# Will this change to a Trainium2 kernel pass its check?

The kernel runs 3 model parts in a row (w2v, aftf, olmo1) on the 8 cores of one Trainium2 chip. It is written with Tile and Bass and kept as a source tree under src/, which a build step joins into one file. The check builds it, runs it in the instruction-level simulator with the race detector on, and compares the outputs with a reference. The source before the change passes.

## The change

~~~diff
--- a/src/w2v/attend.py
+++ b/src/w2v/attend.py
@@ -8,26 +8,26 @@
 from src.w2v.qkv import Heads, Projection
 ENTER = [
     *(("C", 0), ("X", 0), ("N", 0, "p"), ("W", 0), ("C", 1), ("X", 1), ("N", 1, "a"), ("C", 2), ("X", 2), ("T", 0), ("C", 3), ("N", 2, "p"), ("X", 3)),
-    *(("T", 1), ("C", 4), ("B", 0, 2), ("W", 1), ("X", 4), ("Q", 0, 0, 0), ("N", 3, "p"), ("C", 5), ("Q", 0, 0, 1), ("K", 0, 0, 0), ("N", 4, "d")),
-    *(("K", 0, 0, 1), ("C", 6), ("T", 2), ("X", 5, 6), ("T", 3), ("W", 2), ("B", 2, 3), ("C", 7), ("V", 0, 0, 0), ("V", 0, 0, 1), ("T", 4), ("N", 5, "p")),
-    *(("N", 6, "d"), ("C", 8), ("L", 8), ("A",), ("X", 7, 8), ("Q", 0, 1, 0), ("C", 9), ("X", 9), ("Q", 0, 1, 1), ("N", 7, "p"), ("T", 6), ("K", 0, 1, 0)),
-    *(("K", 0, 1, 1), ("N", 9, "d"), ("T", 5), ("N", 8, "p"), ("T", 7)),
+    *(("T", 1), ("C", 4), ("W", 1), ("X", 4), ("T", 2), ("B", 0, 2), ("Q", 0, 0, 0), ("N", 3, "p"), ("C", 5), ("Q", 0, 0, 1), ("K", 0, 0, 0), ("N", 4, "d")),
+    *(("K", 0, 0, 1), ("C", 6), ("X", 5, 6), ("T", 3), ("T", 4), ("W", 2), ("B", 2, 3), ("C", 7), ("V", 0, 0, 0), ("V", 0, 0, 1), ("N", 5, "p"), ("N", 6, "d")),
+    *(("Q", 0, 1, 0), ("Q", 0, 1, 1), ("C", 8), ("L", 8), ("A",), ("X", 7, 8), ("K", 0, 1, 0), ("N", 7, "p"), ("K", 0, 1, 1), ("C", 9), ("X", 9), ("T", 6)),
+    *(("N", 9, "d"), ("T", 5), ("N", 8, "p")),
 ]
+M = ("M",)
 PROJECT = [
-    *(("M",), ("M",), ("V", 0, 1, 0), ("M",), ("M",), ("T", 8), ("M",), ("Q", 1, 0, 0), ("M",), ("M",), ("Q", 1, 0, 1), ("M",), ("M",), ("K", 1, 0, 0)),
-    *(("R", 0, 0), ("M",), ("M",), ("K", 1, 0, 1), ("E", 0, 0, 0), ("M",), ("M",), ("V", 0, 1, 1), ("M",), ("M",), ("T", 9), ("L", 2), ("E", 0, 0, 1)),
-    *(("M",), ("M",), ("V", 1, 0, 0), ("M",), ("M",), ("E", 0, 0, 2), ("Q", 1, 1, 0), ("M",), ("E", 0, 0, 3), ("Q", 1, 1, 1), ("K", 1, 1, 0), ("R", 0, 1)),
-    *(("E", 0, 0, 4), ("K", 1, 1, 1), ("V", 1, 0, 1)),
+    *(M, M, ("T", 7), M, M, ("T", 8), M, M, ("T", 9), ("L", 2), M, M, ("Q", 1, 0, 0), ("R", 0, 0), M, ("Q", 1, 0, 1), M, ("Z", 0, 0), M, ("K", 1, 0, 0), M),
+    *(("E", 0, 0, 0), M, ("K", 1, 0, 1), M, ("E", 0, 0, 1), M, ("V", 0, 1, 0), M, ("E", 0, 0, 2), M, ("V", 0, 1, 1), M, ("E", 0, 0, 3), M, ("Q", 1, 1, 0), M),
+    *(("Q", 1, 1, 1), ("R", 0, 1), ("E", 0, 0, 4), ("K", 1, 1, 0), ("Z", 0, 1), ("K", 1, 1, 1)),
 ]
 MIX_FIRST = [
-    *(("M",), ("M",), ("S", 0, 0), ("E", 0, 1, 0), ("M",), ("M",), ("M",), ("M",), ("S", 0, 1), ("E", 0, 1, 1), ("M",), ("M",), ("M",), ("M",)),
-    *(("V", 1, 1, 0), ("E", 0, 1, 2), ("F", 0, 0), ("M",), ("M",), ("V", 1, 1, 1), ("E", 0, 1, 3), ("F", 0, 1), ("R", 1, 0), ("M",), ("M",)),
-    *(("M",), ("M",), ("E", 0, 1, 4), ("M",), ("M",), ("S", 0, 2), ("E", 1, 0, 0), ("M",), ("M",)),
+    *(("E", 0, 1, 0), ("V", 1, 0, 0), M, M, ("V", 1, 0, 1), ("E", 0, 1, 1), M, M, ("S", 0, 0), M, M, ("E", 0, 1, 2), M, M, ("F", 0, 0), ("S", 0, 1), M, M),
+    *(("E", 0, 1, 3), M, M, ("R", 1, 0), ("V", 1, 1, 0), M, ("F", 0, 1), M, ("E", 0, 1, 4), ("Z", 1, 0), M, M, ("V", 1, 1, 1), M, M, ("S", 0, 2), ("E", 1, 0, 0)),
+    *(M, M),
 ]
 MIX_SECOND = [
-    *(("R", 1, 1), ("F", 0, 2), ("S", 0, 3), ("E", 1, 0, 1), ("F", 0, 3), ("S", 0, 4), ("E", 1, 0, 2), ("E", 1, 0, 3), ("F", 0, 4), ("E", 1, 0, 4)),
-    *(("E", 1, 1, 0), ("E", 1, 1, 1), ("S", 1, 0), ("E", 1, 1, 2), ("S", 1, 1), ("E", 1, 1, 3), ("F", 1, 0), ("S", 1, 2), ("E", 1, 1, 4), ("F", 1, 1)),
-    *(("F", 1, 2), ("S", 1, 3), ("S", 1, 4), ("F", 1, 3), ("F", 1, 4)),
+    *(("E", 1, 0, 1), ("R", 1, 1), ("F", 0, 2), ("S", 0, 3), ("E", 1, 0, 2), ("Z", 1, 1), ("F", 0, 3), ("S", 0, 4), ("E", 1, 0, 3), ("F", 0, 4)),
+    *(("E", 1, 0, 4), ("E", 1, 1, 0), ("E", 1, 1, 1), ("S", 1, 0), ("E", 1, 1, 2), ("S", 1, 1), ("F", 1, 0), ("E", 1, 1, 3), ("S", 1, 2), ("F", 1, 1)),
+    *(("E", 1, 1, 4), ("F", 1, 2), ("S", 1, 3), ("S", 1, 4), ("F", 1, 3), ("F", 1, 4)),
 ]
 def attend(env, more_loads, own):
     tables.switch(env, tables.LOGEXP)
@@ -57,7 +57,8 @@
         "K": lambda *at: proj.queries_or_keys(1, *at),
         "V": proj.values,
         "M": maxima.step,
-        "R": maxima.rows,
+        "R": maxima.turn,
+        "Z": maxima.place,
         "E": mixing.exponentials,
         "S": mixing.sums,
         "F": mixing.turn,
@@ -67,6 +68,7 @@
             steps[kind](*at)
     follow(ENTER)
     follow(PROJECT)
+    proj.last_bank()
     maxima.more_banks()
     follow(MIX_FIRST)
     mixing.more_banks()
--- a/src/w2v/maxima.py
+++ b/src/w2v/maxima.py
@@ -2,27 +2,28 @@
 from src.w2v.config import CHUNKS, E, HALF, HEADS, SEG, SEG_TILES, SEGS
 class Maxima:
     def __init__(self, env, space, heads):
-        self.env, self.heads = env, heads
+        self.env, self.heads, self.turned = env, heads, {}
         self.part = [space.tile([P, SEG_TILES, HEADS, 2], F32, f"max_part{s}") for s in range(SEGS)]
         self.minus = space.tile([P, SEG_TILES, P], BF16, "max_minus")
         self.ps = env.arena.banks((6, 7), [P, HALF], F32, "max_ps")
         env.nc.gpsimd.memset(self.minus[:], 0.0)
         self.units = [(s, i, c, h) for s in range(SEGS) for i in range(SEG_TILES) for c in range(2) for h in range(HEADS)]
     def more_banks(self):
-        self.ps = self.env.arena.banks((2, 3, 6, 7), [P, HALF], F32, "max_ps")
+        self.ps = self.env.arena.banks((6, 7, 2), [P, HALF], F32, "max_ps")
     def step(self):
         nc, (s, i, c, h) = self.env.nc, self.units.pop(0)
         ps, row, col = self.ps(), s * SEG + i * P, s * SEG + c * HALF
         nc.tensor.matmul(ps[:], self.heads.q[:, h, row : row + P], self.heads.k[:, h, col : col + HALF], start=True, stop=True)
         nc.vector.tensor_reduce(self.part[s][:, i, 1 - h, c : c + 1], ps[:], axis=AX.X, op=ALU.max)
-    def rows(self, s, c):
+    def turn(self, s, c):
         nc, (first, last) = self.env.nc, CHUNKS[s][c]
         nc.vector.tensor_reduce(self.minus[:, first:last, ::E], self.part[s][:, first:last], axis=AX.X, op=ALU.max, negate=True)
-        ps = self.env.arena.bank(5, [P, last - first, P], BF16, "max_turn")
+        ps = self.turned[s, c] = self.env.arena.bank(5, [P, last - first, P], BF16, "max_turn")
         for i in range(first, last):
             nc.tensor.transpose(ps[:, i - first, :], self.minus[:, i, :], self.env.consts.identity[:])
-        flat, cols = ps[:].rearrange("p t c -> p (t c)"), slice(s * SEG + first * P, s * SEG + last * P)
-        for h, copy in enumerate((nc.scalar.copy, nc.vector.tensor_copy)):
+    def place(self, s, c):
+        (first, last), flat = CHUNKS[s][c], self.turned.pop((s, c))[:].rearrange("p t c -> p (t c)")
+        for h in range(HEADS):
             o = self.heads.other(h)
-            copy(self.heads.q[o, h, cols], flat[o, :])
+            self.env.nc.vector.tensor_copy(self.heads.q[o, h, s * SEG + first * P : s * SEG + last * P], flat[o, :])
 
--- a/src/w2v/qkv.py
+++ b/src/w2v/qkv.py
@@ -1,7 +1,7 @@
 from src.common.base import ACT, ALU, BANK, BF16, F32, KT, P
 from src.common.stream import fetch, row_runs
 from src.w2v.config import CHUNKS, E, HEADS, SEG_TILES, TILES, TOKENS
-HOW = {(0, 0, 0): "act", (0, 0, 1): "pool", (0, 1, 0): "pool", (0, 1, 1): "pool", (1, 0, 0): "act", (1, 0, 1): "dve", (1, 1, 0): "act", (1, 1, 1): "dve"}
+HOW = {(0, 0, 0): "act", (0, 0, 1): "pool", (0, 1, 0): "pool", (0, 1, 1): "pool", (1, 0, 0): "act", (1, 0, 1): "act", (1, 1, 0): "act", (1, 1, 1): "dve"}
 class Heads:
     def __init__(self, env, space):
         nc = env.nc
@@ -40,6 +40,8 @@
         fetch(env, sems(), self.rows, biases, env.nc.scalar)
     def load(self, j, sem):
         fetch(self.env, sem, self.raw[j], [(self.raw[j][:], row_runs(self.env.ins[f"w2v_w_{'qkv'[j]}"]))])
+    def last_bank(self):
+        self.vps = self.env.arena.banks((3,), [P, BANK // P, P], F32, "v_ps")
     def gained(self, j):
         g = self.gain[:].unsqueeze(2).broadcast_to([P, KT, P])
         self.env.nc.gpsimd.tensor_tensor(self.w[j][:], self.raw[j][:], g, ALU.mult)
@@ -75,11 +77,12 @@
             nc.gpsimd.tensor_copy(dst[own(1), 1, cols], dst[own(1), 0, cols])
             nc.gpsimd.memset(dst[self.heads.extra(0), 0, cols], 0.0)
             return
-        nc.scalar.activation(dst[own(0), 0, cols], ps[own(0), :n], ACT.Identity, bias=bias[own(0), :])
-        if how == "act":
-            nc.scalar.activation(dst[own(1), 1, cols], ps[own(1), :n], ACT.Identity, bias=bias[own(1), :])
-        else:
-            nc.vector.tensor_scalar(dst[own(1), 1, cols], ps[own(1), :n], bias[own(1), :], None, ALU.add)
+        for h in range(HEADS):
+            to, src, b = dst[own(h), h, cols], ps[own(h), :n], bias[own(h), :]
+            if how == "act":
+                nc.scalar.activation(to, src, ACT.Identity, bias=b)
+            else:
+                nc.vector.tensor_scalar(to, src, b, None, ALU.add)
     def values(self, s, c, half):
         nc, heads = self.env.nc, self.heads
         first, last = (s * SEG_TILES + t for t in CHUNKS[s][c])
~~~

## Review

Nothing has been printed yet beyond the change itself, which reorders the step lists in attend.py, splits maxima.rows into turn and place, and moves banks. The question for this look is how attend.py before the change orders its steps and which phases follow one another.

~~~text
$ cat -n src/w2v/attend.py | sed -n '1,80p'
1	from src.common import tables
2	from src.common.base import BF16, CORES, P
3	from src.common.warm import warm
4	from src.w2v.config import OWN
5	from src.w2v.entry import Entry
6	from src.w2v.maxima import Maxima
7	from src.w2v.mixing import Mixing
8	from src.w2v.qkv import Heads, Projection
9	ENTER = [
10	    *(("C", 0), ("X", 0), ("N", 0, "p"), ("W", 0), ("C", 1), ("X", 1), ("N", 1, "a"), ("C", 2), ("X", 2), ("T", 0), ("C", 3), ("N", 2, "p"), ("X", 3)),
11	    *(("T", 1), ("C", 4), ("B", 0, 2), ("W", 1), ("X", 4), ("Q", 0, 0, 0), ("N", 3, "p"), ("C", 5), ("Q", 0, 0, 1), ("K", 0, 0, 0), ("N", 4, "d")),
12	    *(("K", 0, 0, 1), ("C", 6), ("T", 2), ("X", 5, 6), ("T", 3), ("W", 2), ("B", 2, 3), ("C", 7), ("V", 0, 0, 0), ("V", 0, 0, 1), ("T", 4), ("N", 5, "p")),
13	    *(("N", 6, "d"), ("C", 8), ("L", 8), ("A",), ("X", 7, 8), ("Q", 0, 1, 0), ("C", 9), ("X", 9), ("Q", 0, 1, 1), ("N", 7, "p"), ("T", 6), ("K", 0, 1, 0)),
14	    *(("K", 0, 1, 1), ("N", 9, "d"), ("T", 5), ("N", 8, "p"), ("T", 7)),
15	]
16	PROJECT = [
17	    *(("M",), ("M",), ("V", 0, 1, 0), ("M",), ("M",), ("T", 8), ("M",), ("Q", 1, 0, 0), ("M",), ("M",), ("Q", 1, 0, 1), ("M",), ("M",), ("K", 1, 0, 0)),
18	    *(("R", 0, 0), ("M",), ("M",), ("K", 1, 0, 1), ("E", 0, 0, 0), ("M",), ("M",), ("V", 0, 1, 1), ("M",), ("M",), ("T", 9), ("L", 2), ("E", 0, 0, 1)),
19	    *(("M",), ("M",), ("V", 1, 0, 0), ("M",), ("M",), ("E", 0, 0, 2), ("Q", 1, 1, 0), ("M",), ("E", 0, 0, 3), ("Q", 1, 1, 1), ("K", 1, 1, 0), ("R", 0, 1)),
20	    *(("E", 0, 0, 4), ("K", 1, 1, 1), ("V", 1, 0, 1)),
21	]
22	MIX_FIRST = [
23	    *(("M",), ("M",), ("S", 0, 0), ("E", 0, 1, 0), ("M",), ("M",), ("M",), ("M",), ("S", 0, 1), ("E", 0, 1, 1), ("M",), ("M",), ("M",), ("M",)),
24	    *(("V", 1, 1, 0), ("E", 0, 1, 2), ("F", 0, 0), ("M",), ("M",), ("V", 1, 1, 1), ("E", 0, 1, 3), ("F", 0, 1), ("R", 1, 0), ("M",), ("M",)),
25	    *(("M",), ("M",), ("E", 0, 1, 4), ("M",), ("M",), ("S", 0, 2), ("E", 1, 0, 0), ("M",), ("M",)),
26	]
27	MIX_SECOND = [
28	    *(("R", 1, 1), ("F", 0, 2), ("S", 0, 3), ("E", 1, 0, 1), ("F", 0, 3), ("S", 0, 4), ("E", 1, 0, 2), ("E", 1, 0, 3), ("F", 0, 4), ("E", 1, 0, 4)),
29	    *(("E", 1, 1, 0), ("E", 1, 1, 1), ("S", 1, 0), ("E", 1, 1, 2), ("S", 1, 1), ("E", 1, 1, 3), ("F", 1, 0), ("S", 1, 2), ("E", 1, 1, 4), ("F", 1, 1)),
30	    *(("F", 1, 2), ("S", 1, 3), ("S", 1, 4), ("F", 1, 3), ("F", 1, 4)),
31	]
32	def attend(env, more_loads, own):
33	    tables.switch(env, tables.LOGEXP)
34	    work, ring = env.arena.space("work"), env.arena.space("ring", skip=env.arena.base_of_slot(8))
35	    entry = Entry(env, ring)
36	    warm(env, 7, 9.0)
37	    heads = Heads(env, work)
38	    proj = Projection(env, ring, entry.h, heads)
39	    sems = [env.stream.lend() for _ in range(14)]
40	    for kind in "xxxqxxkxvxx":
41	        entry.load(sems.pop()) if kind == "x" else proj.load("qkv".index(kind), sems.pop())
42	    proj.load_vectors(sems.pop)
43	    mix = work.tile([P, CORES, OWN], BF16, "mix")
44	    maxima = Maxima(env, work, heads)
45	    mixing = Mixing(env, work, ring, heads, proj.bias[:, 2:3], mix)
46	    norms = dict(d=env.nc.vector, p=env.nc.gpsimd, a=env.nc.scalar)
47	    steps = {
48	        "C": entry.statistics,
49	        "X": entry.columns_of,
50	        "N": lambda t, e: entry.norm(t, norms[e]),
51	        "A": more_loads,
52	        "W": proj.gained,
53	        "B": proj.biases,
54	        "L": lambda n: env.stream.more(n, entry.stats.last),
55	        "T": entry.turn,
56	        "Q": lambda *at: proj.queries_or_keys(0, *at),
57	        "K": lambda *at: proj.queries_or_keys(1, *at),
58	        "V": proj.values,
59	        "M": maxima.step,
60	        "R": maxima.rows,
61	        "E": mixing.exponentials,
62	        "S": mixing.sums,
63	        "F": mixing.turn,
64	    }
65	    def follow(names):
66	        for kind, *at in names:
67	            steps[kind](*at)
68	    follow(ENTER)
69	    follow(PROJECT)
70	    maxima.more_banks()
71	    follow(MIX_FIRST)
72	    mixing.more_banks()
73	    follow(MIX_SECOND)
74	    env.links.scatter([(own[:], mix[:])], "R p S a -> S p R a")
~~~

That look gave the order: ENTER, PROJECT, maxima.more_banks, MIX_FIRST, mixing.more_banks, MIX_SECOND at lines 68-73, with the tiles made before at lines 35-45. The attend.py lines 32-74 named maxima and mixing as owners of PSUM banks, without showing their bank numbers. The question for this look is which banks, SBUF tiles and engines mixing.py uses for the exponentials, sums and turns, and which data those steps read.

~~~text
$ cat -n src/w2v/mixing.py | sed -n '1,80p'
1	from src.common.base import ACT, ALU, BANK, BF16, CORES, F32, P
2	from src.w2v.config import CHUNKS, E, HEADS, SCALE, SEG, SEG_TILES, SEGS, TAIL
3	class Mixing:
4	    def __init__(self, env, space, wide_space, heads, bias, mix):
5	        self.env, self.heads, self.bias, self.mix = env, heads, bias, mix
6	        (first, second), (third, last) = CHUNKS
7	        assert first[1] - first[0] == last[1] - last[0]
8	        width = lambda chunk: [P, SEG_TILES, HEADS, (chunk[1] - chunk[0]) * P]
9	        turn = space.turns(1, width(first), BF16, "exp_narrow")
10	        wide = [wide_space.tile(width(chunk), BF16, f"exp_wide{s}") for s, chunk in enumerate((second, third))]
11	        self.ex = [[turn(), wide[0]], [wide[1], turn()]]
12	        self.rec = space.turns(2, [P, HEADS], F32, "mix_rec")
13	        self.rows = space.turns(2, [P, HEADS, E], BF16, "mix_rows")
14	        self.ps = env.arena.banks((0,), [P, HEADS, BANK], F32, "exp_ps")
15	        self.sum = env.arena.banks((4,), [P, HEADS, E + 1], F32, "mix_ps")
16	        self.turn_ps = env.arena.banks((5,), [P, P], BF16, "mix_turn")
17	        self.open = {}
18	    def exponentials(self, s, c, j):
19	        nc, heads, ps = self.env.nc, self.heads, self.ps()
20	        a, b = (s * SEG + t * P for t in CHUNKS[s][c])
21	        key = s * SEG + j * P
22	        for h in range(HEADS):
23	            nc.tensor.matmul(ps[:, h, : b - a], heads.k[:, h, key : key + P], heads.q[:, h, a:b], start=True, stop=True)
24	        nc.scalar.activation(self.ex[s][c][:, j], ps[:, :, : b - a], ACT.Exp, scale=SCALE)
25	    def more_banks(self):
26	        self.ps = self.env.arena.banks((2, 0), [P, HEADS, BANK], F32, "exp_ps")
27	        self.sum = self.env.arena.banks((4, 6), [P, HEADS, E + 1], F32, "mix_ps")
28	        self.turn_ps = self.env.arena.banks((5, 7), [P, P], BF16, "mix_turn")
29	    def sums(self, s, i):
30	        nc = self.env.nc
31	        c = next(c for c, (a, b) in enumerate(CHUNKS[s]) if a <= i < b)
32	        at, ps = (i - CHUNKS[s][c][0]) * P, self.sum()
33	        for h in range(HEADS):
34	            for j in range(SEG_TILES):
35	                v = self.heads.v[:, s * SEG_TILES + j, h, :]
36	                nc.tensor.matmul(ps[:, h, :], self.ex[s][c][:, j, h, at : at + P], v, start=j == 0, stop=j == SEG_TILES - 1)
37	        rec, rows = self.rec(), self.rows()
38	        self.open[s, i] = rows
39	        nc.vector.reciprocal(rec[:], ps[:, :, E])
40	        nc.vector.tensor_tensor(rows[:], ps[:, :, 0:E], rec[:].unsqueeze(2).broadcast_to([P, HEADS, E]), ALU.mult)
41	    def turn(self, s, i):
42	        nc, rows, tp = self.env.nc, self.open.pop((s, i)), self.turn_ps()
43	        nc.tensor.transpose(tp[:], rows[:].rearrange("p h e -> p (h e)"), self.env.consts.identity[:])
44	        t = s * SEG_TILES + i
45	        if t < CORES:
46	            dst = self.mix[:, t, TAIL:].rearrange("p (two t) -> p two t", two=2)
47	            src = tp[:].rearrange("p (t two) -> p two t", two=2)
48	        else:
49	            first = (t - CORES) * (P // TAIL)
50	            dst = self.mix[:, first : first + P // TAIL, 0:TAIL]
51	            src = tp[:].rearrange("p (o t) -> p o t", t=TAIL)
52	        nc.scalar.activation(dst, src, ACT.Identity, bias=self.bias)
~~~

The attend.py lines showed calls of env.arena.space and base_of_slot but not the definition of the arena. The question for this grep is where the functions for banks, bank and space are defined.

~~~text
$ grep -rnE 'arena|def banks|def bank\b|def space|\.banks\(|\.bank\(' src
src/olmo1/plan.py:14:        self.space = self.env.arena.space("work")
src/olmo1/finish.py:12:    ps = env.arena.bank(4 + t, [P, OUT], F32, "share_ps")
src/olmo1/glu.py:9:        self.sides = [[env.arena.bank(2 * side + i, [P, TOKENS], F32, f"glu_ps{side}{i}") for i in range(2)] for side in range(2)]
src/olmo1/glu.py:64:        return [self.env.arena.bank(4 * (1 - t) + c, [P, BANK], F32, "down_ps") for c in range(WIDTH // BANK)]
src/schedule.py:3:from src.common.arena import SIDE, SLOTS, Arena
src/schedule.py:17:    env.arena = Arena(stack, tc)
src/schedule.py:18:    env.hold = env.arena.space("hold")
src/schedule.py:22:    env.stream = Stream(env, env.arena.space("ring").turns(SLOTS, [P, SLOT], BF16, "slot"))
src/schedule.py:29:            side = env.arena.space("lands", skip=SIDE)
src/common/norm.py:39:        self.stat = lambda what: env.arena.bank(bank, [P, self.n], F32, f"{name}_{what}")
src/common/norm.py:72:    ps = env.arena.bank(bank, [P, tiles], F32, f"{name}_ps")
src/common/warm.py:5:    ps = env.arena.bank(bank, [P, BANK], F32, "warm_ps")
src/common/arena.py:14:        self.sbuf = stack.enter_context(tc.sbuf_pool(name="arena", bufs=1))
src/common/arena.py:23:    def space(self, zone, skip=0, size=None):
src/common/arena.py:27:    def bank(self, number, shape, dtype, name):
src/common/arena.py:30:    def banks(self, numbers, shape, dtype, name):
src/common/arena.py:31:        return Turns(lambda i: self.bank(numbers[i % len(numbers)], shape, dtype, name))
src/common/arena.py:39:    def __init__(self, arena, zone, at, end):
src/common/arena.py:40:        self.arena, self.zone, self.at, self.end = arena, zone, at, end
src/common/arena.py:47:        return self.arena.sbuf.tile(shape, dtype, name=name, offset=self._take(shape, dtype))
src/common/arena.py:50:        return Turns(lambda i: self.arena.sbuf.tile(shape, dtype, name=name, offset=places[i % n]))
src/common/arena.py:55:        return Space(self.arena, self.zone, at, self.at)
src/common/arena.py:57:        return Space(self.arena, self.zone, self.at, self.end)
src/common/stream.py:1:from src.common.arena import SLOTS
src/common/mlp.py:21:        self.ups = [env.arena.bank(b, [P, n], F32, f"{name}_up{b}") for b in banks]
src/common/lands.py:6:        space = env.arena.space("lands")
src/common/lands.py:14:        nc, space = env.nc, env.arena.space("lands")
src/common/lands.py:25:        space = env.arena.space("lands")
src/common/project.py:6:        self.held = [env.arena.bank(b, [P, self.per, n], F32, f"{name}{i}") for i, b in enumerate(numbers)]
src/common/rows.py:4:    ps = env.arena.bank(bank, [tokens, KT, P], BF16, f"{name}_ps")
src/common/rows.py:12:    ps = env.arena.bank(bank, [P, KT, tokens], BF16, f"{name}_ps")
src/common/columns.py:21:        ps = env.arena.bank(bank, [P, total], BF16, f"turn_{group}")
src/common/env.py:9:    arena: Any = None
src/aftf/near.py:22:            ps = self.env.arena.bank(3 + r % 2, [P, TILES, P], BF16, "near_turn")
src/aftf/mlp.py:9:        work = env.arena.space("work")
src/aftf/mlp.py:11:        self.ups = [env.arena.bank(i, [P, TOKENS], F32, f"aftf_up_ps{i}") for i in range(HID_TILES)]
src/aftf/mlp.py:33:        banks = [env.arena.bank(b, [P, TOKENS], F32, f"aftf_down_ps{b}") for b in (4, 5, 6)]
src/aftf/mlp.py:54:        nc, ps, first = self.env.nc, self.env.arena.bank(4, [P, 2, KT // 2 * OWN], F32, "aftf_sum_ps"), None
src/aftf/features.py:19:        ps = self.env.arena.bank(bank, [P, TOKENS], F32, f"aftf_proj{j}")
src/aftf/features.py:41:        ps = self.env.arena.bank(bank, [P, TILES, P], BF16, f"{name}_turn")
(58 lines in all)
~~~

The grep placed the arena in src/common/arena.py. In the new lists F (0, 1) stands between R (1, 0) and Z (1, 0), and both max_turn and mix_turn name bank 5. The question is how bank places a tile and what it does with an older live tile.

~~~text
$ cat -n src/common/arena.py | sed -n '1,75p'
1	from math import prod
2	from concourse import mybir
3	from src.common.base import KIB
4	SLOT_BYTES = 8 * KIB
5	SLOTS = 17
6	ZONES = dict(hold=11 * KIB, lands=24 * KIB + 512, work=36 * KIB, ring=SLOTS * SLOT_BYTES)
7	SIDE = 12 * KIB
8	LIMIT = 207 * KIB + 768
9	ALIGN = 32
10	BANK_BYTES = 2 * KIB
11	class Arena:
12	    def __init__(self, stack, tc):
13	        assert sum(ZONES.values()) <= LIMIT, sum(ZONES.values())
14	        self.sbuf = stack.enter_context(tc.sbuf_pool(name="arena", bufs=1))
15	        self.psum = stack.enter_context(tc.psum_pool(name="banks", bufs=1))
16	        self.base, at = {}, 0
17	        for name, size in ZONES.items():
18	            self.base[name] = at
19	            at += size
20	    @staticmethod
21	    def base_of_slot(n):
22	        return n * SLOT_BYTES
23	    def space(self, zone, skip=0, size=None):
24	        end = self.base[zone] + (ZONES[zone] if size is None else skip + size)
25	        assert end <= self.base[zone] + ZONES[zone]
26	        return Space(self, zone, self.base[zone] + skip, end)
27	    def bank(self, number, shape, dtype, name):
28	        assert number * BANK_BYTES + prod(shape[1:]) * mybir.dt.size(dtype) <= 8 * BANK_BYTES
29	        return self.psum.tile(shape, dtype, name=name, offset=number * BANK_BYTES)
30	    def banks(self, numbers, shape, dtype, name):
31	        return Turns(lambda i: self.bank(numbers[i % len(numbers)], shape, dtype, name))
32	class Turns:
33	    def __init__(self, make):
34	        self.make, self.count = make, 0
35	    def __call__(self):
36	        self.count += 1
37	        return self.make(self.count - 1)
38	class Space:
39	    def __init__(self, arena, zone, at, end):
40	        self.arena, self.zone, self.at, self.end = arena, zone, at, end
41	    def _take(self, shape, dtype):
42	        at, size = self.at, prod(shape[1:]) * mybir.dt.size(dtype)
43	        self.at += -(-size // ALIGN) * ALIGN
44	        assert self.at <= self.end, f"{self.zone}: {self.at - self.end} bytes too many"
45	        return at
46	    def tile(self, shape, dtype, name):
47	        return self.arena.sbuf.tile(shape, dtype, name=name, offset=self._take(shape, dtype))
48	    def turns(self, n, shape, dtype, name):
49	        places = [self._take(shape, dtype) for _ in range(n)]
50	        return Turns(lambda i: self.arena.sbuf.tile(shape, dtype, name=name, offset=places[i % n]))
51	    def sub(self, size):
52	        at = self.at
53	        self.at += -(-size // ALIGN) * ALIGN
54	        assert self.at <= self.end
55	        return Space(self.arena, self.zone, at, self.at)
56	    def over(self):
57	        return Space(self.arena, self.zone, self.at, self.end)
~~~

The answer is that bank, arena.py lines 27-29, passes a fixed offset of number times BANK_BYTES to psum.tile and checks no liveness itself. The question for this grep is which files in docs describe a pool tile placed with an offset.

~~~text
$ grep -rnE 'offset=|stale|implicit(ly)? release|overlapping tile|still (live|in use)|released (tile|before)|use.after' docs
(library or docs, not printed)
~~~

The grep in docs pointed to programming-models/02-tile.md lines 48-65 on tiles with offsets. The question is what happens when an older tile is used after an overlapping tile was written.

~~~text
$ cat -n docs/trainium-docs/programming-models/02-tile.md | sed -n '26,100p'
(library or docs, not printed)
~~~

The page answered that the first write of a tile placed with an offset waits for the last use of overlapping tiles written before it, so F (0, 1) writing bank 5 would wait for Z (1, 0), which comes later in the source. The question is whether src/ keeps source order per engine or lets the scheduler reorder.

~~~text
$ grep -rnE 'manual_schedule|TileContext|priority|no_reorder|in_order|sched|tile_critical|declare_|reuse_waits|add_manual_dep' src
src/main.py:1:from src import schedule
src/main.py:6:    schedule.run(tc, ins, outs)
src/schedule.py:19:    stack.enter_context(tc.manual_schedule(engines={ENG.PE, ENG.SP, ENG.Activation, ENG.DVE}))
src/common/section.py:14:    with env.tc.tile_critical(name=name, done=done):
src/common/stream.py:16:    with env.tc.tile_critical(name="fetch", done={(sem, 16 * len(transfers)): [tile]}):
src/common/order.py:8:        env.tc.add_manual_dep(raw, earlier.ins.name, WAIT, reason="order of the kernel")
src/common/order.py:12:        env.tc.add_manual_dep(later.ins, earlier.ins.name, ORDER, reason="order of the kernel")
~~~

The answer is schedule.py line 19: a manual schedule for PE, SP, Activation and DVE, so their source order likely holds. In the new list an M stands between F (0, 1) and Z (1, 0). The question is where that page tells how manual_schedule keeps the order of each engine and where a cycle is reported.

~~~text
$ grep -rnE 'manual_schedule|Deadlock detected|last use' docs/trainium-docs/programming-models
(library or docs, not printed)
~~~

The grep pointed to programming-models/02-tile.md lines 184-206, where listed engines issue in written order and a slot freed only later on the same engine stops the compile. The question is what the whole section says of slots and cycles that run through several engines.

~~~text
$ cat -n docs/trainium-docs/programming-models/02-tile.md | sed -n '182,216p'
(library or docs, not printed)
~~~

The section answered that PE, Activation and DVE issue in written order, and that a pool slot freed only behind its waiter on the same engine stops the compile. A cycle over two engines was not spelled out. The question is what CHUNKS and SEG_TILES in config.py are, which decide the sizes of max_turn and the M counts.

~~~text
$ cat -n src/w2v/config.py | sed -n '1,40p'
1	from src.common.base import P
2	TOKENS = 1280
3	TILES = TOKENS // P
4	SEG = 640
5	SEGS = TOKENS // SEG
6	SEG_TILES = SEG // P
7	E = 64
8	HEADS = 2
9	SCALE = 0.125
10	EPS = 1e-5
11	CHUNKS = (((0, 2), (2, 5)), ((0, 3), (3, 5)))
12	HALF = SEG // 2
13	TAIL, EVEN, ODD = 32, 64, 64
14	OWN = TAIL + EVEN + ODD
15	REST = slice(0, TAIL + EVEN)
16	NEXT = slice(TAIL + EVEN, OWN)
17	HEAD_ROWS = 1024
18	FULL = 2
19	VECTORS = ["w2v_b_o", "w2v_g_m", "w2v_b_m", "w2v_b_up", "w2v_b_down"]
~~~

The printed lines answered: CHUNKS gives max_turn, one tile in bank 5, three blocks of P columns at (1, 0). The lines read so far did not show the present maxima.py, only its diff. The question for this read is whether the printed source of maxima.py matches that diff, with the units popped in order and a DVE reduce behind each M matmul.

~~~text
$ cat -n src/w2v/maxima.py | sed -n '1,40p'
1	from src.common.base import ALU, AX, BF16, F32, P
2	from src.w2v.config import CHUNKS, E, HALF, HEADS, SEG, SEG_TILES, SEGS
3	class Maxima:
4	    def __init__(self, env, space, heads):
5	        self.env, self.heads = env, heads
6	        self.part = [space.tile([P, SEG_TILES, HEADS, 2], F32, f"max_part{s}") for s in range(SEGS)]
7	        self.minus = space.tile([P, SEG_TILES, P], BF16, "max_minus")
8	        self.ps = env.arena.banks((6, 7), [P, HALF], F32, "max_ps")
9	        env.nc.gpsimd.memset(self.minus[:], 0.0)
10	        self.units = [(s, i, c, h) for s in range(SEGS) for i in range(SEG_TILES) for c in range(2) for h in range(HEADS)]
11	    def more_banks(self):
12	        self.ps = self.env.arena.banks((2, 3, 6, 7), [P, HALF], F32, "max_ps")
13	    def step(self):
14	        nc, (s, i, c, h) = self.env.nc, self.units.pop(0)
15	        ps, row, col = self.ps(), s * SEG + i * P, s * SEG + c * HALF
16	        nc.tensor.matmul(ps[:], self.heads.q[:, h, row : row + P], self.heads.k[:, h, col : col + HALF], start=True, stop=True)
17	        nc.vector.tensor_reduce(self.part[s][:, i, 1 - h, c : c + 1], ps[:], axis=AX.X, op=ALU.max)
18	    def rows(self, s, c):
19	        nc, (first, last) = self.env.nc, CHUNKS[s][c]
20	        nc.vector.tensor_reduce(self.minus[:, first:last, ::E], self.part[s][:, first:last], axis=AX.X, op=ALU.max, negate=True)
21	        ps = self.env.arena.bank(5, [P, last - first, P], BF16, "max_turn")
22	        for i in range(first, last):
23	            nc.tensor.transpose(ps[:, i - first, :], self.minus[:, i, :], self.env.consts.identity[:])
24	        flat, cols = ps[:].rearrange("p t c -> p (t c)"), slice(s * SEG + first * P, s * SEG + last * P)
25	        for h, copy in enumerate((nc.scalar.copy, nc.vector.tensor_copy)):
26	            o = self.heads.other(h)
27	            copy(self.heads.q[o, h, cols], flat[o, :])
~~~

The printed lines answered: M sends a PE matmul and a DVE reduce. The written order closes a cycle over PE and DVE through bank 5. The question for the check is whether the build reports that cycle.

## Verdict

1. The change splits maxima.rows (maxima.py lines 18-27) into turn and place. Before, max_turn in bank 5 was written and copied out within one step, so no other tile of bank 5 came between.
2. Mixing.turn takes mix_turn from bank 5 (mixing.py lines 16 and 42). The new MIX_FIRST runs R (1, 0), V, M, F (0, 1), M, E (0, 1, 4), Z (1, 0).
3. According to 02-tile.md, the first write of a tile placed with an offset waits for the last use of overlapping tiles written earlier. The PE transpose of F (0, 1), mixing.py line 43, therefore likely waits for the DVE copies of Z (1, 0).
4. schedule.py line 19 fixes the written order on PE and DVE. The M after F (0, 1) puts a matmul behind that transpose on PE, and its DVE tensor_reduce (maxima.py lines 16-17) stands ahead of Z (1, 0). The cycle is closed.
5. MIX_SECOND repeats it: F (0, 2) takes bank 5 first (mixing.py line 28), and S (0, 3) puts its reciprocal (line 39) ahead of Z (1, 1).
6. Other hazards: the new lists hold 20 and 20 M steps for 2*5*2*2 = 40 units, so pop does not run dry. The moved bank 3 of values was not worked through fully and stays open with less weight.
7. The cycle weighs most.

Forecast: deadlock.

## The check

~~~text
tile_stack_w2v_aftf_olmo1.py: 44 modules, 1525 lines
E   concourse.bass_interp.DeadlockException: Deadlock detected!
E   Tile slot_1274 (needed by I-5709, InstRemoteWaitInc from src/common/stream.py:16) is waiting for a slot of tag 'offset=155136 bytes=8192 bufs=1 align_bytes=32' of pool 'arena' (bufs=1); live tiles on the bytes of that tag's free slots: h_all_129.
E   Tile mix_turn_933 (needed by I-934, InstMatmult from src/w2v/mixing.py:43) is waiting for a slot of tag 'offset=10240 bytes=2048 bufs=1 align_bytes=32' of pool 'banks' (bufs=1); all of that tag's slots are held by max_turn_917.
E   If the tiles on a line above must be live at the same time, raise bufs= for their tag or give some of them another tag.
E   If tiles on the same bytes must be live at the same time, give one of them other bytes, for example with offset= or a larger ring window.
Core 0 deadlocked waiting for tile slot slot_1274 (space=SB, bytes=1048576, tag=Some("offset=155136 bytes=8192 bufs=1 align_bytes=32_arena_95")) in I-5709
Core 0 deadlocked waiting for tile slot mix_turn_933 (space=PSUM, bytes=262144, tag=Some("offset=10240 bytes=2048 bufs=1 align_bytes=32_banks_98")) in I-934
(cores stuck: [0]; every core's waits and its program are in check.log)
1 failed
~~~

## Finding the cause

The check answered that the build finds a cycle: mix_turn_933 waits for bank 5, held by max_turn_917, and slot_1274 waits for h_all_129. The question for this grep is which blocked instructions check.log lists beside I-934, and whether the h_all wait is a consequence.

~~~text
$ grep -rnE 'I-934|max_turn_917|h_all_129|maxima.py|qkv.py|mixing.py|blocked' check.log
2:Core 0, ins I-935, InstActivation from src/w2v/mixing.py:52 deadlocked waiting for instruction I-934, InstMatmult from src/w2v/mixing.py:43 to complete in instruction I-935
3:Core 0, ins I-937, InstMatmult from src/w2v/maxima.py:16 deadlocked waiting for instruction I-934, InstMatmult from src/w2v/mixing.py:43 to start in instruction I-937
4:Core 0, ins I-938, InstTensorReduce from src/w2v/maxima.py:17 deadlocked waiting for instruction I-937, InstMatmult from src/w2v/maxima.py:16 to complete in instruction I-938
5:Core 0, ins I-940, InstMatmult from src/w2v/mixing.py:23 deadlocked waiting for instruction I-937, InstMatmult from src/w2v/maxima.py:16 to start in instruction I-940
6:Core 0, ins I-941, InstMatmult from src/w2v/mixing.py:23 deadlocked waiting for instruction I-940, InstMatmult from src/w2v/mixing.py:23 to start in instruction I-941
7:Core 0, ins I-942, InstActivation from src/w2v/mixing.py:24 deadlocked waiting for instruction I-941, InstMatmult from src/w2v/mixing.py:23 to complete in instruction I-942
8:Core 0, ins I-942, InstActivation from src/w2v/mixing.py:24 deadlocked waiting for instruction I-940, InstMatmult from src/w2v/mixing.py:23 to complete in instruction I-942
9:Core 0, ins I-942, InstActivation from src/w2v/mixing.py:24 deadlocked waiting for instruction I-935, InstActivation from src/w2v/mixing.py:52 to start in instruction I-942
10:Core 0, ins I-943, InstTensorCopy from src/w2v/maxima.py:28 deadlocked waiting for instruction I-938, InstTensorReduce from src/w2v/maxima.py:17 to start in instruction I-943
11:Core 0, ins I-944, InstTensorCopy from src/w2v/maxima.py:28 deadlocked waiting for instruction I-943, InstTensorCopy from src/w2v/maxima.py:28 to start in instruction I-944
12:Core 0, ins I-946, InstMatmult from src/w2v/maxima.py:16 deadlocked waiting for instruction I-941, InstMatmult from src/w2v/mixing.py:23 to start in instruction I-946
13:Core 0, ins I-947, InstTensorReduce from src/w2v/maxima.py:17 deadlocked waiting for instruction I-946, InstMatmult from src/w2v/maxima.py:16 to complete in instruction I-947
14:Core 0, ins I-947, InstTensorReduce from src/w2v/maxima.py:17 deadlocked waiting for instruction I-944, InstTensorCopy from src/w2v/maxima.py:28 to start in instruction I-947
15:Core 0, ins I-949, InstMatmult from src/w2v/maxima.py:16 deadlocked waiting for instruction I-946, InstMatmult from src/w2v/maxima.py:16 to start in instruction I-949
16:Core 0, ins I-950, InstTensorReduce from src/w2v/maxima.py:17 deadlocked waiting for instruction I-949, InstMatmult from src/w2v/maxima.py:16 to complete in instruction I-950
17:Core 0, ins I-950, InstTensorReduce from src/w2v/maxima.py:17 deadlocked waiting for instruction I-947, InstTensorReduce from src/w2v/maxima.py:17 to start in instruction I-950
18:Core 0, ins I-951, InstMatmult from src/w2v/qkv.py:94 deadlocked waiting for instruction I-949, InstMatmult from src/w2v/maxima.py:16 to start in instruction I-951
[cut]
~~~

The answer is that check.log lines 2-11 print the chain of waits from I-934 over I-937 and I-938 to the copies I-943 and I-944. V at qkv.py line 94 is stuck behind it, so the h_all wait is likely a consequence. The question is whether taking F out of both open spans of max_turn lets the check pass.

The message names mix_turn_933 at offset 10240, which is bank 5, held by max_turn_917. In the new MIX_FIRST, F (0, 1) stands between R (1, 0) and Z (1, 0). Its transpose I-934 (mixing.py line 43) needs bank 5, which is free after the copies I-943 and I-944 of place (maxima.py line 28). check.log shows the M matmul I-937 behind I-934 on PE, the reduce I-938 waiting for I-937, and I-943 behind I-938 on DVE. The split of rows into turn and place with F in between set it off. MIX_SECOND likely closes a second cycle: F (0, 2) takes bank 5 first (mixing.py line 28), and the reciprocal of S (0, 3) precedes Z (1, 1). The wait of slot_1274 for h_all_129 is likely a consequence, since V is stuck too.

~~~diff
--- a/src/w2v/attend.py
+++ b/src/w2v/attend.py
@@ -21,7 +21,7 @@
 ]
 MIX_FIRST = [
     *(("E", 0, 1, 0), ("V", 1, 0, 0), M, M, ("V", 1, 0, 1), ("E", 0, 1, 1), M, M, ("S", 0, 0), M, M, ("E", 0, 1, 2), M, M, ("F", 0, 0), ("S", 0, 1), M, M),
-    *(("E", 0, 1, 3), M, M, ("R", 1, 0), ("V", 1, 1, 0), M, ("F", 0, 1), M, ("E", 0, 1, 4), ("Z", 1, 0), M, M, ("V", 1, 1, 1), M, M, ("S", 0, 2), ("E", 1, 0, 0)),
+    *(("E", 0, 1, 3), M, M, ("R", 1, 0), ("V", 1, 1, 0), M, M, ("E", 0, 1, 4), ("Z", 1, 0), M, M, ("F", 0, 1), ("V", 1, 1, 1), M, M, ("S", 0, 2), ("E", 1, 0, 0)),
     *(M, M),
 ]
 MIX_SECOND = [
--- a/src/w2v/mixing.py
+++ b/src/w2v/mixing.py
@@ -25,7 +25,7 @@
     def more_banks(self):
         self.ps = self.env.arena.banks((2, 0), [P, HEADS, BANK], F32, "exp_ps")
         self.sum = self.env.arena.banks((4, 6), [P, HEADS, E + 1], F32, "mix_ps")
-        self.turn_ps = self.env.arena.banks((5, 7), [P, P], BF16, "mix_turn")
+        self.turn_ps = self.env.arena.banks((7, 5), [P, P], BF16, "mix_turn")
     def sums(self, s, i):
         nc = self.env.nc
         c = next(c for c, (a, b) in enumerate(CHUNKS[s]) if a <= i < b)
~~~

The build likely finds an order, since F (0, 1) now follows Z (1, 0), F (0, 2) takes bank 7 and F (0, 3) takes bank 5 after Z (1, 1). The simulator then likely runs to the end without a race, and the outputs likely match the reference.

~~~text
tile_stack_w2v_aftf_olmo1.py: 44 modules, 1525 lines
Relative error of output 0 in the simulator: 3.455e-03
Relative error of output 1 in the simulator: 4.429e-03
Relative error of output 2 in the simulator: 5.473e-03
1 passed
~~~

The fix was run again with one part left out at a time (lines of the changed kernel):
- src/w2v/attend.py:24: needed; without it: E   concourse.bass_interp.DeadlockException: Deadlock detected!
- src/w2v/mixing.py:28: needed; without it: E   concourse.bass_interp.DeadlockException: Deadlock detected!

## Why

The change splits rows in src/w2v/maxima.py into turn and place, and its lists in src/w2v/attend.py put F (0, 1) between R (1, 0) and Z (1, 0). The build stopped: mix_turn_933, needed by the PE transpose I-934, waited for bank 5, held by max_turn_917. In check.log the M matmul I-937 waits for I-934, its DVE reduce I-938 for I-937, and the copy I-943 of place for I-938. With F (0, 1) behind Z (1, 0) and F (0, 2) in bank 7 the check passed; with either edit alone left out, it deadlocked. No run isolates whether the M between F and Z was needed. In these runs the check deadlocked where a mix_turn of bank 5 stood between the transposes and copies of a max_turn there, and passed where none did.

Read before the verdict: src/w2v/attend.py:1-80, src/w2v/mixing.py:1-80, src/common/arena.py:1-75, docs/trainium-docs/programming-models/02-tile.md:26-100, docs/trainium-docs/programming-models/02-tile.md:182-216, src/w2v/config.py:1-40, src/w2v/maxima.py:1-40.
